# Will this change to a Trainium2 kernel pass its check?

The kernel runs 4 model parts in a row (eva02, gmlpl, whispd, pythia410) on the 8 cores of one Trainium2 chip. It is written with Tile and Bass and kept as a source tree under src/, which a build step joins into one file. The check builds it, runs it in the instruction-level simulator with the race detector on, and compares the outputs with a reference. The source before the change passes.

## The change

~~~diff
--- a/src/common/rows.py
+++ b/src/common/rows.py
@@ -1,6 +1,7 @@
 from concourse.mybir import AluOpType as Alu
 from concourse.mybir import ActivationFunctionType as Act
 from src.common.section import wait
+from src.common.warm import warm
 def turn_slots(env, s, k, rows, dst, banks, cols, gain, bias, on_act, free=None):
     nc, n = env.nc, rows.shape[1]
     ready = []
@@ -10,6 +11,7 @@
         for b in range(n):
             tr = nc.tensor.transpose(ps[:, b * 128:(b + 1) * 128], rows[:, b, kt * 128:(kt + 1) * 128], k.ident[:])
         t = s.pe(tr)
+        warm(env, s, k, 1)
         g, o = cols(gain, kt), cols(bias, kt)
         if kt in on_act:
             wait(nc.scalar, t)
--- a/src/eva02/attention.py
+++ b/src/eva02/attention.py
@@ -91,7 +91,7 @@
                 self.maximum(0)
                 self.exponential(0)
                 self.scores(1)
-                warm(self.env, self.s, self.k, 6)
+                warm(self.env, self.s, self.k, 8)
             if r + 1 < self.n:
                 self.maximum(r + 1)
                 self.exponential(r + 1)
@@ -121,7 +121,7 @@
         s.keep([a, b], w.part, self.env.arena.pairs[pair])
     def finish(self):
         self.run(self.n + 1 - self.round)
-        warm(self.env, self.s, self.k, 3)
+        warm(self.env, self.s, self.k, 5)
         for i in range(self.w.n):
             self.out(i)
 
--- a/src/eva02/own.py
+++ b/src/eva02/own.py
@@ -11,7 +11,7 @@
     ps = env.arena.pair(pair, 512, w.own)
     ticks = sum_rows(env, s, k, ps, w.land, w.own, w.n, 16, bias=p.brow[0][:], residual=w.xo, free=free)
     s.keep(ticks[-1], w.land, w.xo, p.brow[0], k.picks[16][0], k.ident, k.ones)
-    warm(env, s, k, 8)
+    warm(env, s, k, 12)
     t = row_stats(env, s, w.ln, [(ps[:, h, :], ticks[h]) for h in range(2)], c.EPS)
     for h in range(2):
         wait(nc.scalar, w.ln.read[h])
@@ -25,7 +25,7 @@
     ps = env.arena.pair(pair, 512, w.own)
     ticks = sum_rows(env, s, k, ps, w.land, w.own, w.n, 16, bias=p.brow[1][:], free=free)
     s.keep(ticks[-1], w.land, p.brow[1], k.picks[16][0], k.ones)
-    warm(env, s, k, 10)
+    warm(env, s, k, 14)
     out = []
     for h in range(2):
         wait(nc.vector, ticks[h])
--- a/src/pythia410/attention.py
+++ b/src/pythia410/attention.py
@@ -11,6 +11,7 @@
     for i in range(3):
         tr = nc.tensor.transpose(ps[:, i, :], p.qkv[:, i, :], k.ident[:c.B, :c.B])
     t = s.pe(tr)
+    warm(env, s, k, 3)
     flat, step = p.qd[:].rearrange("p b n -> p (b n)"), 2 * c.B + 1
     wait(nc.vector, t)
     for h in range(2):
@@ -37,7 +38,7 @@
     wait(nc.vector, e)
     wait(nc.vector, s.dve(nc.vector.reciprocal(p.sum[:], p.sum[:])))
     u = s.dve(nc.vector.tensor_scalar(out=p.p[:], in0=p.p[:], scalar1=p.sum[:], scalar2=None, op0=Alu.mult))
-    warm(env, s, k, 10)
+    warm(env, s, k, 12)
     pt, pn = env.arena.bank16(banks[1], n), env.arena.bank16(banks[2], n, 1)
     wait(nc.tensor, u)
     t0 = s.pe(nc.tensor.transpose(pt, p.p[:, 0:c.PAST], k.ident[:n, :n]))
--- a/src/pythia410/project.py
+++ b/src/pythia410/project.py
@@ -2,6 +2,7 @@
 from concourse.mybir import ActivationFunctionType as Act
 from src.common.norm import row_apply, row_stats
 from src.common.section import wait
+from src.common.warm import warm
 from src.pythia410 import config as c
 def enter(env, s, p, k, y, pair, free=None):
     nc = env.nc
@@ -53,6 +54,7 @@
         mm = nc.tensor.matmul(ps, lhsT=p.ha[:, kt, :], rhs=p.wqkv[:, kt].rearrange("p a n -> p (a n)"), start=False, stop=kt == c.KT - 1)
     t = s.pe(mm)
     s.keep(t, p.ha, p.wqkv, p.bqkv, k.ones)
+    warm(env, s, k, 8)
     heads = ps[:, 0:256].rearrange("p (h e) -> p h e", h=4)
     out = p.qkv[:, 0:2, :].rearrange("p a (h e) -> p (a h) e", h=2)
     lo, hi = heads[:, :, 0:n], heads[:, :, n:2 * n]
--- a/src/pythia410/steps.py
+++ b/src/pythia410/steps.py
@@ -10,7 +10,7 @@
         warm(env, s, k, idle)
         t = p.cols.turn(env, k.ident, s)
         u = project.enter(env, s, p, k, y, 0)
-        warm(env, s, k, 12)
+        warm(env, s, k, 16)
         ha, hm = project.activations(env, s, p, k, (4, 6), u, t)
         got = project.qkv(env, s, p, k, 2, ha)
         u, v = attention.place(env, s, p, k, 4, got, ha)
--- a/src/schedule.py
+++ b/src/schedule.py
@@ -29,7 +29,7 @@
 CHUNKS = list(range(pc.B // pc.CHUNK))
 def program(env, k, stream, e, g, w, q):
     ea, eb, ga, gb = e.w["a"], e.w["b"], g.w["a"], g.w["b"]
-    pa, pb = Pipeline(env, e, k, "a", 1), Pipeline(env, e, k, "b", 1)
+    pa, pb = Pipeline(env, e, k, "a", 2), Pipeline(env, e, k, "b", 2)
     e.cols2.clear(env)
     w.cols.clear(env)
     eload.first(env, e, stream)
@@ -44,9 +44,8 @@
     k.select(env)
     with meet(env, "a", ea.rows[:]) as m:
         eva.attend(env, pb, 4)
-        eva.own_rows(env, k, e, "a", pb, idle=2)
+        eva.own_rows(env, k, e, "a", pb)
         m.gather(ea.xn[:], SPREAD, a=16)
-    gload.weights(env, g, stream, after=ea.x1)
     with meet(env, "b", eb.land[:]) as m:
         eva.attend(env, pb)
         m.scatter(eb.part[:], a=16)
@@ -54,27 +53,32 @@
     with meet(env, "a", ea.st_all[:]) as m:
         eva.gate(env, k, e, "a")
         m.gather(ea.st_rows[:], STATS)
-    wload.weights_early(env, w, stream, after=ea.ht)
-    whisp.source_turn(env, k, w)
-    with meet(env, "a", ea.land[:]) as m:
-        eva.down(env, k, e, "a")
-        m.scatter(ea.part[:], a=16)
+    gload.weights(env, g, stream, after=ea.ht)
     with meet(env, "b", eb.rows[:]) as m:
         eva.own_rows(env, k, e, "b", 2)
         m.gather(eb.xn[:], SPREAD, a=16)
+    with meet(env, "a", ea.land[:]) as m:
+        eva.down(env, k, e, "a", idle=4)
+        m.scatter(ea.part[:], a=16)
+    wload.attention_weights(env, w, stream, after=ea.mv)
+    eva.gate(env, k, e, "b", [0])
     with meet(env, "a", ga.rows[:], env.y0[0:2]) as m:
-        eva.finish(env, k, e, "a", 1, idle=4)
+        eva.finish(env, k, e, "a", 2)
         gmlp.norm_rows(env, g, "a", ea.out)
         m.gather(ga.xn[:], SPREAD, a=16)
         m.gather(ea.out[:], TO_DRAM, a=16)
+    eva.gate(env, k, e, "b", [1])
+    gmlp.ahead(env, k, g)
     with meet(env, "a", ga.st_all[:]) as m:
-        gmlp.ahead(env, k, g)
-        gmlp.project_in(env, k, g, "a", main=False, idle=6)
+        gmlp.project_in(env, k, g, "a", main=False)
         m.gather(ga.st_rows[:], STATS)
+    wload.ffn_weights(env, w, stream, after=ga.ht)
+    wenter.residual_rows(env, w)
     eva.store(env, ea)
-    wenter.residual_rows(env, w)
     gmlp.project_main(env, k, g, "a")
-    whisp.source_keys(env, k, w)
+    with meet(env, "b", eb.st_all[:]) as m:
+        eva.gate(env, k, e, "b", [2])
+        m.gather(eb.st_rows[:], STATS)
     with meet(env, "a", w.land[:, 0, :], ga.land[:]) as m:
         gmlp.mix(env, k, g, "a")
         m.scatter(g.part3[:], whisp.TO_OWNERS, a=wc.OWN)
@@ -83,44 +87,44 @@
     with meet(env, "a", w.xb[:]) as m:
         whisp.enter_rows(env, k, w, g.bout, 0)
         m.gather(w.y1[:], whisp.TO_ALL)
-    eva.gate(env, k, e, "b", [0])
+    whisp.source_turn(env, k, w)
     with meet(env, "a", w.mg[:]) as m:
         whisp.self_attend(env, k, w)
         m.gather(w.mix[:], STATS)
-    with meet(env, "b", eb.st_all[:]) as m:
-        eva.gate(env, k, e, "b", [1, 2])
-        m.gather(eb.st_rows[:], STATS)
-    whisp.source_values(env, k, w)
-    wload.weights_late(env, w, stream)
-    gmlp.finish(env, k, g, "a", ea.out, 1)
+    whisp.source_keys(env, k, w)
+    whisp.source_values(env, k, w, range(3))
+    with meet(env, "b", eb.land[:]) as m:
+        eva.down(env, k, e, "b", [0])
+        whisp.source_values(env, k, w, range(3, 6))
+        wload.output_weights(env, w, stream)
+        eva.down(env, k, e, "b", [1, 2])
+        m.scatter(eb.part[:], a=16)
     with meet(env, "a", w.pays[:], env.y1[0:2]) as m:
         whisp.cross_attend(env, k, w)
         m.scatter(w.pay[:], "R (S a) n -> S a R n", a=wc.OWN)
+        gmlp.finish(env, k, g, "a", ea.out, 1)
         m.gather(ga.out[:], TO_DRAM, a=16)
     gmlp.store(env, ga)
-    eva.down(env, k, e, "b", [0])
     with meet(env, "a", w.xn[:]) as m:
         whisp.join(env, k, w)
         m.gather(w.xn2[:], whisp.TO_ALL)
-    with meet(env, "b", eb.land[:]) as m:
-        eva.down(env, k, e, "b", [1, 2])
-        m.scatter(eb.part[:], a=16)
-    with meet(env, "a", w.land[:, 0, :]) as m:
-        whisp.feed_forward(env, k, w)
-        m.scatter(w.pd[:], whisp.TO_OWNERS, a=wc.OWN)
     with meet(env, "b", gb.rows[:], env.y0[2:5]) as m:
         eva.finish(env, k, e, "b", 1)
         gmlp.norm_rows(env, g, "b", eb.out)
         m.gather(gb.xn[:], SPREAD, a=16)
         m.gather(eb.out[:], TO_DRAM, a=16)
-    pload.keys(env, q, stream, CHUNKS[:3])
+    pload.keys(env, q, stream, CHUNKS[:3], after=w.cmixt)
+    with meet(env, "a", w.land[:, 0, :]) as m:
+        whisp.feed_forward(env, k, w)
+        m.scatter(w.pd[:], whisp.TO_OWNERS, a=wc.OWN)
+    eva.store(env, eb)
+    with meet(env, "b", gb.st_all[:]) as m:
+        gmlp.project_in(env, k, g, "b", main=False)
+        m.gather(gb.st_rows[:], STATS)
     with meet(env, "a", w.y[:]) as m:
         whisp.finish(env, k, w)
         m.gather(w.y2own[:], whisp.TO_ALL)
-    eva.store(env, eb)
-    with meet(env, "b", gb.st_all[:]) as m:
-        gmlp.project_in(env, k, g, "b")
-        m.gather(gb.st_rows[:], STATS)
+    gmlp.project_main(env, k, g, "b")
     pythia.turn_keys(env, k, q, CHUNKS[:3])
     pload.keys(env, q, stream, CHUNKS[3:])
     with meet(env, "b", gb.land[:]) as m:
@@ -130,18 +134,18 @@
     pload.weights(env, q, stream)
     pload.values(env, q, stream)
     pcache.prepare(env, q)
-    with meet(env, "b", env.y1[2:4]) as m:
-        gmlp.finish(env, k, g, "b", eb.out, 1)
-        m.gather(gb.out[:], TO_DRAM, a=16)
-    gmlp.store(env, gb)
     pythia.turn_keys(env, k, q, CHUNKS[3:])
     with meet(env, "a", q.land[:, 0, :]) as m:
         pythia.tokens(env, k, q, w.y)
         m.scatter(q.part[:], whisp.TO_OWNERS, a=pc.OWN)
+    with meet(env, "b", env.y1[2:4]) as m:
+        gmlp.finish(env, k, g, "b", eb.out, 1)
+        m.gather(gb.out[:], TO_DRAM, a=16)
     whisp.store(env, w)
     with meet(env, "a", q.y[:]) as m:
         pythia.finish(env, k, q)
         m.gather(q.yown[:], whisp.TO_ALL)
+    gmlp.store(env, gb)
     pythia.store(env, q)
 def run(tc, ins, outs):
     env = Env(tc, ins, outs, ZONES)
--- a/src/whispd/load.py
+++ b/src/whispd/load.py
@@ -8,15 +8,15 @@
         [(p.mem, p.mem[:], s("whispd_mem").rearrange("(i p) d -> p i d", p=128))],
         [(p.wckv, p.wckv[:, :, i, :], by_k(env, n)) for i, n in enumerate(("ck", "cv"))],
         p.cols.loads() + [(p.bv, p.bv[:, i, :], s("whispd_b_" + n).unsqueeze(0)) for i, n in enumerate(("v", "cv"))])
-def weights_early(env, p, stream, after=None):
+def attention_weights(env, p, stream, after=None):
     s = env.src
     stream.load(
         [(p.wqkv, p.wqkv[:, :, i, :], by_k(env, n)) for i, n in enumerate(("k", "q", "v"))],
-        [(p.brow[i], p.brow[i][:], s("whispd_b_" + n).unsqueeze(0)) for i, n in enumerate(("o", "co", "down"))],
         [(p.wcq, p.wcq[:], by_k(env, "cq"))],
-        [(p.wup, p.wup[:], by_k(env, "up"))],
-        [(p.wdown, p.wdown[:], by_k(env, "down"))], after=after)
-def weights_late(env, p, stream, after=None):
+        [(p.brow[i], p.brow[i][:], s("whispd_b_" + n).unsqueeze(0)) for i, n in enumerate(("o", "co", "down"))], after=after)
+def ffn_weights(env, p, stream, after=None):
+    stream.load([(p.wup, p.wup[:], by_k(env, "up"))], [(p.wdown, p.wdown[:], by_k(env, "down"))], after=after)
+def output_weights(env, p, stream, after=None):
     stream.load([(p.wo, p.wo[:], by_k(env, "o"))], [(p.wco, p.wco[:], by_k(env, "co"))], after=after)
 def mask(env, p):
     nc = env.nc
--- a/src/whispd/source.py
+++ b/src/whispd/source.py
@@ -31,12 +31,12 @@
         out.append(s.dve(nc.vector.tensor_scalar(out=p.ckt[g][:].rearrange("p (h n) -> p h n", h=2), in0=ps, scalar1=p.cols(f"b_ck{g}"), scalar2=None, op0=Alu.add)))
         s.keep(out[-1], p.ckt[g], env.arena.pairs[pairs[g]])
     return out
-def values(env, s, p, k, banks, free=None):
+def values(env, s, p, k, banks, tiles):
     nc = env.nc
     out = []
-    for i in range(c.ST):
-        ps = env.arena.bank(banks[i % 2], c.COLS)
-        wait(nc.tensor, free if i < 2 else out[i - 2])
+    for n, i in enumerate(tiles):
+        ps = env.arena.bank(banks[n % 2], c.COLS)
+        wait(nc.tensor, out[n - 2] if n > 1 else None)
         nc.tensor.matmul(ps, lhsT=k.ones[:], rhs=p.bv[:, 1, :], start=True, stop=False)
         for kt in range(c.KT):
             mm = nc.tensor.matmul(ps, lhsT=p.memt[:, kt, i * 128:(i + 1) * 128], rhs=p.wckv[:, kt, 1, :], start=False, stop=kt == c.KT - 1)
--- a/src/whispd/steps.py
+++ b/src/whispd/steps.py
@@ -19,9 +19,9 @@
     with Section(env, "whisp_source_k") as s:
         s.keep(source.keys(env, s, p, (0, 1), None), p.cols.cols)
         s.keep(s.now("pe"), p.wckv, p.memt)
-def source_values(env, k, p):
+def source_values(env, k, p, tiles):
     with Section(env, "whisp_source_v") as s:
-        source.values(env, s, p, k, (4, 5))
+        source.values(env, s, p, k, (4, 5), tiles)
 def enter_rows(env, k, p, bias, pair, idle=0):
     with Section(env, "whisp_enter") as s:
         warm(env, s, k, idle)
@@ -29,6 +29,7 @@
 def self_attend(env, k, p, idle=0):
     with Section(env, "whisp_self") as s:
         warm(env, s, k, idle)
+        warm(env, s, k, 14)
         t = row_norm(env, s, [p.ln[0]], [(p.xb[:], p.xn[:], None)], c.EPS)
         s.keep(t, p.xb)
         ready = turn(env, s, p, k, p.xn, p.ht, (4, 6), "g_a", "b_a", t)
@@ -43,7 +44,7 @@
         ps = a.pair(0, 384, c.T)
         ticks = back(env, s, k, ps, c.T, p.mixt, p.wo, p.brow[0], [(k.ident[:c.T, :c.T], p.xb)], u)
         s.keep(ticks[-1], p.mixt, p.wo, p.brow[0], p.xb, k.ones)
-        warm(env, s, k, 10)
+        warm(env, s, k, 14)
         t, low = norm_sum(env, s, p.ln[1], ps, ticks, p.hi, p.lo, p.xn)
         ready = turn(env, s, p, k, p.xn, p.ht, (4, 6), "g_c", "b_c", t)
         s.keep(ready, p.xn)
@@ -54,13 +55,14 @@
     a = env.arena
     with Section(env, "whisp_join") as s:
         warm(env, s, k, idle)
+        warm(env, s, k, 12)
         t = cross_attention.join(env, s, p)
         u = cross_attention.turn_mix(env, s, p, k, 4, t)
         ps = a.pair(0, 384, c.OWN)
         mine = k.own[c.OWN][:]
         ticks = back(env, s, k, ps, c.OWN, p.cmixt, p.wco, p.brow[1], [(mine, p.hi), (mine, p.lo)], u)
         s.keep(ticks[-1], p.cmixt, p.wco, p.brow[1], p.hi, p.lo, k.own[c.OWN], k.ones)
-        warm(env, s, k, 10)
+        warm(env, s, k, 14)
         t, low = norm_sum(env, s, p.ln[2], ps, ticks, p.oh, p.ol, p.xn2)
         s.keep(t, p.xn2)
         s.keep(low, a.pairs[0])
@@ -70,6 +72,7 @@
         ready = turn(env, s, p, k, p.xn, p.ht, (4, 6), "g_m", "b_m", None)
         s.keep(s.now("pe"), p.xn)
         hid = ffn.up(env, s, p, (0, 1, 2), ready)
+        warm(env, s, k, 2)
         ffn.down_partial(env, s, p, 2, hid, ready)
         s.keep(hid, env.arena.pairs[0], env.arena.pairs[1])
 def finish(env, k, p, idle=0):
~~~

## Review

The diff moves many loads and sections in src/schedule.py and splits the whispd loads into attention_weights, ffn_weights and output_weights. Starting from that hunk: what order of sections, loads and memory zones did src/schedule.py hold before the change?

~~~text
$ cat -n src/schedule.py | sed -n '1,80p'
1	from concourse import mybir
2	from concourse.mybir import dt
3	from src.common.constants import Constants
4	from src.common.env import Env
5	from src.common.exchange import SPREAD, STATS, meet
6	from src.common.stream import Stream
7	from src.eva02 import config as ec
8	from src.eva02 import load as eload
9	from src.eva02 import steps as eva
10	from src.eva02.attention import Pipeline
11	from src.eva02.plan import Plan as EvaPlan
12	from src.gmlpl import config as gc
13	from src.gmlpl import load as gload
14	from src.gmlpl import steps as gmlp
15	from src.gmlpl.plan import Plan as GmlpPlan
16	from src.pythia410 import cache as pcache
17	from src.pythia410 import config as pc
18	from src.pythia410 import load as pload
19	from src.pythia410 import steps as pythia
20	from src.pythia410.plan import Plan as PythiaPlan
21	from src.whispd import config as wc
22	from src.whispd import enter as wenter
23	from src.whispd import load as wload
24	from src.whispd import steps as whisp
25	from src.whispd.plan import Plan as WhispPlan
26	ZONES = (("const", 1792), ("front", 43520), ("main", 22528), ("wave_a", 33856), ("wave_b", 44288), ("side", 58496), ("link", 8192))
27	ORDERED = {mybir.EngineType.PE, mybir.EngineType.Activation, mybir.EngineType.DVE, mybir.EngineType.Pool}
28	TO_DRAM = "R (b a) d -> S b (R a) d"
29	CHUNKS = list(range(pc.B // pc.CHUNK))
30	def program(env, k, stream, e, g, w, q):
31	    ea, eb, ga, gb = e.w["a"], e.w["b"], g.w["a"], g.w["b"]
32	    pa, pb = Pipeline(env, e, k, "a", 1), Pipeline(env, e, k, "b", 1)
33	    e.cols2.clear(env)
34	    w.cols.clear(env)
35	    eload.first(env, e, stream)
36	    wload.mask(env, w)
37	    eload.second(env, e, stream)
38	    wload.source(env, w, stream)
39	    eva.project(env, k, e)
40	    eload.third(env, e, stream)
41	    with meet(env, "a", ea.land[:]) as m:
42	        eva.attend(env, pa)
43	        m.scatter(ea.part[:], a=16)
44	    k.select(env)
45	    with meet(env, "a", ea.rows[:]) as m:
46	        eva.attend(env, pb, 4)
47	        eva.own_rows(env, k, e, "a", pb, idle=2)
48	        m.gather(ea.xn[:], SPREAD, a=16)
49	    gload.weights(env, g, stream, after=ea.x1)
50	    with meet(env, "b", eb.land[:]) as m:
51	        eva.attend(env, pb)
52	        m.scatter(eb.part[:], a=16)
53	    eva.columns(env, k, e)
54	    with meet(env, "a", ea.st_all[:]) as m:
55	        eva.gate(env, k, e, "a")
56	        m.gather(ea.st_rows[:], STATS)
57	    wload.weights_early(env, w, stream, after=ea.ht)
58	    whisp.source_turn(env, k, w)
59	    with meet(env, "a", ea.land[:]) as m:
60	        eva.down(env, k, e, "a")
61	        m.scatter(ea.part[:], a=16)
62	    with meet(env, "b", eb.rows[:]) as m:
63	        eva.own_rows(env, k, e, "b", 2)
64	        m.gather(eb.xn[:], SPREAD, a=16)
65	    with meet(env, "a", ga.rows[:], env.y0[0:2]) as m:
66	        eva.finish(env, k, e, "a", 1, idle=4)
67	        gmlp.norm_rows(env, g, "a", ea.out)
68	        m.gather(ga.xn[:], SPREAD, a=16)
69	        m.gather(ea.out[:], TO_DRAM, a=16)
70	    with meet(env, "a", ga.st_all[:]) as m:
71	        gmlp.ahead(env, k, g)
72	        gmlp.project_in(env, k, g, "a", main=False, idle=6)
73	        m.gather(ga.st_rows[:], STATS)
74	    eva.store(env, ea)
75	    wenter.residual_rows(env, w)
76	    gmlp.project_main(env, k, g, "a")
77	    whisp.source_keys(env, k, w)
78	    with meet(env, "a", w.land[:, 0, :], ga.land[:]) as m:
79	        gmlp.mix(env, k, g, "a")
80	        m.scatter(g.part3[:], whisp.TO_OWNERS, a=wc.OWN)
~~~

The lines gave the order: weights_early at line 57 and source_turn at line 58 stood before eva.down of "a", and the zones sit at line 26. The import at line 25 names src/whispd/plan.py. Where does that plan place wqkv, wup, wdown, wo, wco, wckv and memt, and who shares those bytes?

~~~text
$ cat -n src/whispd/plan.py | sed -n '1,80p'
1	from src.common.arena import BF16, F32
2	from src.common.columns import Columns
3	from src.common.norm import NormBuffers
4	from src.whispd import config as c
5	class Plan:
6	    def __init__(self, env, k):
7	        a, s = env.arena, env.src
8	        t = a["side"].take
9	        self.wckv = t("w_wckv", [128, c.KT, 2, c.COLS])
10	        self.wqkv = t("w_wqkv", [128, c.KT, 3, c.COLS])
11	        self.wcq = t("w_wcq", [128, c.KT, c.COLS])
12	        self.wup = t("w_wup", [128, c.KT, c.FF])
13	        self.wdown = t("w_wdown", [128, c.FK, c.D])
14	        self.ckt = [t(f"w_ckt{g}", [n, c.SRC]) for g, (_, n) in enumerate(c.GROUPS)]
15	        self.cv = t("w_cv", [128, c.ST, c.COLS])
16	        self.bv = t("w_bv", [1, 2, c.COLS])
17	        self.brow = [t(f"w_brow{i}", [1, c.D]) for i in range(3)]
18	        self.mask = t("w_mask", [c.T, c.T])
19	        self.pay = t("w_pay", [c.T, c.PAY], F32)
20	        at = a["side"].at
21	        self.pd = t("w_pd", [c.T, c.D])
22	        self.y2own = t("w_y2own", [c.OWN, c.D])
23	        a["side"].rewind(at)
24	        self.hi = t("w_hi", [c.T, c.D])
25	        self.lo = t("w_lo", [c.T, c.D])
26	        at = a["side"].at
27	        self.mem = t("w_mem", [128, c.ST, c.D])
28	        self.memt = t("w_memt", [128, c.KT, c.SRC])
29	        end = a["side"].at
30	        a["side"].rewind(at)
31	        self.wo = t("w_wo", [128, c.KT, c.D])
32	        self.wco = t("w_wco", [128, c.KT, c.D])
33	        assert a["side"].at == end
34	        self.hid = t("w_hid", [128, c.FK, c.T])
35	        self.land = t("w_land", [c.T, 1, c.D])
36	        vec = [(n, s("whispd_" + n), 128) for n in ("g_a", "b_a", "g_c", "b_c", "g_m", "b_m", "b_up")]
37	        for n in ("b_q", "b_k", "b_cq", "b_ck"):
38	            vec += [(f"{n}{g}", env.ins["whispd_" + n][x:x + m], m) for g, (x, m) in enumerate(c.GROUPS)]
39	        self.cols = Columns(env, a["side"], "w", 6, vec)
40	        self.tokens(env, k)
41	    def tokens(self, env, k):
42	        zone = env.arena["main"]
43	        zone.rewind(env.main_free)
44	        t = zone.take
45	        at = zone.at
46	        self.mix = t("w_mix", [c.HALF, c.COLS])
47	        zone.rewind(at)
48	        self.pays = t("w_pays", [c.OWN, 8, c.PAY], F32)
49	        zone.rewind(at)
50	        self.x0 = t("w_x0", [c.OWN, c.D])
51	        self.y1 = t("w_y1", [c.OWN, c.D])
52	        self.xn2 = t("w_xn2", [c.OWN, c.D])
53	        at = zone.at
54	        self.y = t("w_y", [c.T, c.D])
55	        zone.rewind(at)
56	        self.xb = t("w_xb", [c.T, c.D])
57	        self.xn = t("w_xn", [c.T, c.D])
58	        self.ln = [NormBuffers(zone, f"w_ln{i}", n, c.D, k.power) for i, n in enumerate((c.T, c.T, c.OWN))]
59	        self.ht = t("w_ht", [128, c.KT, c.T])
60	        self.q = [t(f"w_q{g}", [n, c.T]) for g, (_, n) in enumerate(c.GROUPS)]
61	        self.kt = [t(f"w_kt{g}", [n, c.T]) for g, (_, n) in enumerate(c.GROUPS)]
62	        self.v = t("w_v", [c.T, c.COLS])
63	        self.neg = t("w_neg", [c.T, c.HEADS], F32)
64	        self.sum = t("w_sum", [c.T, c.HEADS], F32)
65	        self.p = t("w_p", [c.HALF, c.HEADS, c.T])
66	        self.pt = t("w_pt", [c.T, c.HEADS, c.HALF])
67	        self.mixt = t("w_mixt", [128, c.KT, c.T])
68	        self.cmixt = t("w_cmixt", [128, c.KT, c.OWN])
69	        self.oh = t("w_oh", [c.OWN, c.D])
70	        self.ol = t("w_ol", [c.OWN, c.D])
71	        self.fm = t("w_fm", [c.OWN, 4, 24], F32)
72	        zone = env.arena["wave_a"]
73	        t, start = zone.take, zone.at
74	        self.mg = t("w_mg", [c.HALF, 8, c.COLS])
75	        zone.rewind(start)
76	        self.cp = [t(f"w_cp{h}", [c.T, c.SRC]) for h in range(2)]
77	        zone.rewind(start)
78	        self.cmix = t("w_cmix", [c.OWN, 2, c.D])
79	        self.cpt = [t(f"w_cpt{h}", [128, c.ST, c.T]) for h in range(2)]
80	        zone.rewind(start)
~~~

The plan rewinds at line 30, so w_wo and w_wco lie over w_mem and w_memt (lines 27-33), while wup and wdown have side bytes of their own in the lines printed. The diff moves the new output_weights just behind source_values of range(3, 6). Which keeps do the turn, keys and values bodies of src/whispd/source.py register for mem, memt, wckv, bv and cv?

~~~text
$ cat -n src/whispd/source.py | sed -n '1,60p'
1	from concourse.mybir import AluOpType as Alu
2	from src.common.section import wait
3	from src.whispd import config as c
4	def turn_memory(env, s, p, k, banks, free=None):
5	    nc = env.nc
6	    done = []
7	    for kt in range(c.KT):
8	        ps = env.arena.bank16(banks[kt % len(banks)], c.SRC)
9	        wait(nc.tensor, free if kt < len(banks) else done[kt - len(banks)])
10	        for i in range(c.ST):
11	            tr = nc.tensor.transpose(ps[:, i * 128:(i + 1) * 128], p.mem[:, i, kt * 128:(kt + 1) * 128], k.ident[:])
12	        t = s.pe(tr)
13	        if kt % 2:
14	            wait(nc.scalar, t)
15	            done.append(s.act(nc.scalar.copy(p.memt[:, kt, :], ps)))
16	        else:
17	            wait(nc.vector, t)
18	            done.append(s.dve(nc.vector.tensor_copy(p.memt[:, kt, :], ps)))
19	    s.keep(t, p.mem, k.ident)
20	    return done
21	def keys(env, s, p, pairs, ready, free=None):
22	    nc = env.nc
23	    out = []
24	    wait(nc.tensor, ready, free)
25	    for g, (x, m) in enumerate(c.GROUPS):
26	        ps = env.arena.pair(pairs[g], 384, m)
27	        for h in range(2):
28	            for kt in range(c.KT):
29	                mm = nc.tensor.matmul(ps[:, h, :], lhsT=p.wckv[:, kt, 0, x:x + m], rhs=p.memt[:, kt, h * 384:(h + 1) * 384], start=kt == 0, stop=kt == c.KT - 1)
30	        wait(nc.vector, s.pe(mm))
31	        out.append(s.dve(nc.vector.tensor_scalar(out=p.ckt[g][:].rearrange("p (h n) -> p h n", h=2), in0=ps, scalar1=p.cols(f"b_ck{g}"), scalar2=None, op0=Alu.add)))
32	        s.keep(out[-1], p.ckt[g], env.arena.pairs[pairs[g]])
33	    return out
34	def values(env, s, p, k, banks, free=None):
35	    nc = env.nc
36	    out = []
37	    for i in range(c.ST):
38	        ps = env.arena.bank(banks[i % 2], c.COLS)
39	        wait(nc.tensor, free if i < 2 else out[i - 2])
40	        nc.tensor.matmul(ps, lhsT=k.ones[:], rhs=p.bv[:, 1, :], start=True, stop=False)
41	        for kt in range(c.KT):
42	            mm = nc.tensor.matmul(ps, lhsT=p.memt[:, kt, i * 128:(i + 1) * 128], rhs=p.wckv[:, kt, 1, :], start=False, stop=kt == c.KT - 1)
43	        t = s.pe(mm)
44	        wait(nc.scalar, t)
45	        out.append(s.act(nc.scalar.copy(p.cv[:, i, :], ps)))
46	    s.keep(t, p.memt, p.wckv, k.ones, p.bv)
47	    s.keep(out[-1], p.cv, *env.arena.homes(banks))
48	    return out
~~~

The import at line 6 of src/schedule.py names src/common/stream.py, whose load carries the new after arguments and the output_weights load over mem and memt. What does Stream.load wait for before its DMAs write a tile, and on which queue do they stand?

~~~text
$ cat -n src/common/stream.py | sed -n '1,50p'
1	RING = 12
2	class Stream:
3	    def __init__(self, env, ring=RING):
4	        self.env = env
5	        self.sems = [env.tc.alloc_semaphore(f"load_{i}") for i in range(ring)]
6	        self.next = 0
7	        self.queues = {"sp": env.nc.sync, "act": env.nc.scalar}
8	    def load(self, *groups, queue="sp", after=None):
9	        issue = self.queues[queue]
10	        done = {}
11	        with self.env.tc.tile_critical(name="load", done=done):
12	            if after is not None:
13	                issue.keepalive_nop([issue.lower_ap(after[:])])
14	            for group in groups:
15	                sem = self.sems[self.next % len(self.sems)]
16	                self.next += 1
17	                count = 0
18	                for _, out, src in group:
19	                    issue.dma_start(out=out, in_=src).then_inc(sem, 16)
20	                    count += 16
21	                done[(sem, count)] = list({id(t): t[:] for t, _, _ in group}.values())
22	                if after is not None:
23	                    done[(sem, count)].append(after[:])
24	                    after = None
~~~

Stream.load puts its DMAs under tile_critical on the sync queue by default (queue="act" selects the scalar queue), takes semaphores in turn from a ring of 12 and lists the written tiles, and an after tile if given, in done (lines 7-24). values keeps memt and cv once per call at source.py:46-47. The import at source.py:2 names section: what do keep, the section exit and wait do, and does keep cover a tile per instruction or per section?

~~~text
$ cat -n src/common/section.py | sed -n '1,75p'
1	from collections import namedtuple
2	Tick = namedtuple("Tick", "line n")
3	class Line:
4	    def __init__(self, tc, name, step=1):
5	        self.sem, self.step, self.n = tc.alloc_semaphore(name), step, 0
6	    def mark(self, inst):
7	        inst.then_inc(self.sem, self.step)
8	        self.n += self.step
9	        return Tick(self, self.n)
10	    @property
11	    def now(self):
12	        return Tick(self, self.n)
13	def flat(ticks):
14	    for t in ticks:
15	        if isinstance(t, (list, tuple)) and not isinstance(t, Tick):
16	            yield from flat(t)
17	        elif t is not None:
18	            yield t
19	def wait(engine, *ticks):
20	    top = {}
21	    for t in flat(ticks):
22	        if t.n > top.get(t.line, 0):
23	            top[t.line] = t.n
24	    for line, n in top.items():
25	        engine.wait_ge(line.sem, n)
26	class Section:
27	    def __init__(self, env, name):
28	        self.env, self.name, self.done = env, name, {}
29	        self.lines, self.kept = env.lines, {}
30	    def __enter__(self):
31	        for line in self.lines.values():
32	            line.n = 0
33	        self.guard = self.env.tc.tile_critical(name=self.name, done=self.done)
34	        self.guard.__enter__()
35	        return self
36	    def __exit__(self, *error):
37	        if error[0] is None:
38	            for (_, line), (tensor, n) in self.kept.items():
39	                self.done.setdefault((line.sem, n), []).append(tensor[:])
40	            for line in self.lines.values():
41	                if line.n:
42	                    self.done.setdefault((line.sem, line.n), [])
43	        return self.guard.__exit__(*error)
44	    def pe(self, inst):
45	        return self.lines["pe"].mark(inst)
46	    def act(self, inst):
47	        return self.lines["act"].mark(inst)
48	    def dve(self, inst):
49	        return self.lines["dve"].mark(inst)
50	    def pool(self, inst):
51	        return self.lines["pool"].mark(inst)
52	    def now(self, name):
53	        return self.lines[name].now
54	    def keep(self, ticks, *tensors):
55	        for tick in flat([ticks]):
56	            for tensor in tensors:
57	                key = tensor.name, tick.line
58	                if tick.n > self.kept.get(key, (None, 0))[1]:
59	                    self.kept[key] = tensor, tick.n
~~~

Section collects per tensor and line the highest tick into done and restarts line counts at zero on entry (lines 30-42). The diff adds warm to turn_slots, qkv and self_attend, so its bank matters. What PSUM bank does warm write, and how does the arena hold the banks?

~~~text
$ grep -rnE 'def |take|bank|pair|warm|matmul|overlap|alloc|rewind|home' src/common
src/common/norm.py:5:def chunks(n, most=512):
src/common/norm.py:11:    def __init__(self, zone, name, rows, n, power):
src/common/norm.py:15:        self.st = zone.take(f"{name}_st", [rows, parts, STATS], F32)
src/common/norm.py:16:        self.mv = zone.take(f"{name}_mv", [rows, 2], F32)
src/common/norm.py:17:def power(env, s, x, eps, power, ready):
src/common/norm.py:22:def row_stats(env, s, buf, src, eps, ready=None):
src/common/norm.py:37:def row_apply(env, s, buf, out, src, ready, free=None):
src/common/norm.py:43:def row_norm(env, s, bufs, jobs, eps):
src/common/warm.py:2:def warm(env, s, k, n):
src/common/warm.py:7:        mm = env.nc.tensor.matmul(env.arena.bank(BANK), lhsT=k.ident[:], rhs=from_ident, start=True, stop=True)
src/common/warm.py:9:    s.keep(t, k.ident, *env.arena.homes([BANK]))
src/common/section.py:4:    def __init__(self, tc, name, step=1):
src/common/section.py:5:        self.sem, self.step, self.n = tc.alloc_semaphore(name), step, 0
src/common/section.py:6:    def mark(self, inst):
src/common/section.py:11:    def now(self):
src/common/section.py:13:def flat(ticks):
src/common/section.py:19:def wait(engine, *ticks):
src/common/section.py:27:    def __init__(self, env, name):
src/common/section.py:30:    def __enter__(self):
src/common/section.py:36:    def __exit__(self, *error):
src/common/section.py:44:    def pe(self, inst):
src/common/section.py:46:    def act(self, inst):
src/common/section.py:48:    def dve(self, inst):
src/common/section.py:50:    def pool(self, inst):
src/common/section.py:52:    def now(self, name):
src/common/section.py:54:    def keep(self, ticks, *tensors):
src/common/arena.py:8:    def __init__(self, nc, name, start, end):
src/common/arena.py:10:    def take(self, name, shape, dtype=BF16):
src/common/arena.py:16:        tensor = self.nc.alloc_sbuf_tensor_at(name, list(shape), dtype, offset=self.at)
src/common/arena.py:20:    def rewind(self, to=None):
src/common/arena.py:23:    def __init__(self, nc, zones):
src/common/arena.py:26:        self.slab = nc.alloc_sbuf_tensor("arena", [128, TOP - nc.sbuf_base], U8)
src/common/arena.py:32:        self.pairs = [nc.alloc_psum_tensor(f"banks{i}", [128, 1 + (i < 3), 512], F32) for i in range(5)]
src/common/arena.py:33:    def __getitem__(self, name):
src/common/arena.py:35:    def span(self, name, first, last):
src/common/arena.py:38:    def homes(self, banks):
src/common/arena.py:39:        return [self.pairs[i] for i in sorted({HOME[b] for b in banks})]
src/common/arena.py:40:    def bank(self, i, n=512, rows=128):
src/common/arena.py:41:        return self.pairs[HOME[i]][:rows, i % 2 if i < 6 else 0, :n]
src/common/arena.py:42:    def bank16(self, i, n=1024, rows=128):
(86 lines in all)
~~~

The grep showed that warm issues matmuls into BANK and keeps ident and the homes of BANK (warm.py:7 and 9), and PSUM is shared through pairs; BANK's number was not shown. The diff interleaves the meet blocks anew and puts a load inside one. From the import at src/schedule.py:5: which semaphores and landing guards do meet, scatter and gather use?

~~~text
$ cat -n src/common/exchange.py | sed -n '1,80p'
1	from contextlib import contextmanager
2	from src.common.env import GROUPS
3	SCATTER = "R (S a) b n -> S (R a) b n"
4	SPREAD = "R (b a) n -> S (R a) b n"
5	STATS = "R p f -> S p R f"
6	class Meeting:
7	    def __init__(self, cc, dsts):
8	        self.cc, self.left = cc, list(zip(dsts, cc.sems))
9	    def send(self, src, **word):
10	        dst, sem = self.left.pop(0)
11	        inc = self.cc.remote_dma_broadcast_einops(dst, src, remote_sem=sem, **word)
12	        self.cc.wait_inc(sem, inc, acquire=[dst])
13	    def gather(self, src, pattern, **sizes):
14	        self.send(src, repeat=pattern, sizes=sizes or None)
15	    def scatter(self, src, pattern=SCATTER, **sizes):
16	        self.send(src, rearrange=pattern, sizes=sizes)
17	@contextmanager
18	def meet(env, stream, *dsts):
19	    with env.tc.collective(replica_groups=GROUPS, shared_outs=list(dsts), sems=len(dsts), stream=stream) as cc:
20	        yield Meeting(cc, dsts)
~~~

Each meet opens one collective on a named stream with shared_outs landings (exchange.py:18-20); engines stay in the library, not shown. The diff now runs gmlp.finish of "a" behind cross_attend, and w_cp, w_cpt and w_cmix lie in wave_a (whispd/plan.py:72-79). From the import at src/schedule.py:15: where do the ga and gb tiles lie relative to these?

~~~text
$ cat -n src/gmlpl/plan.py | sed -n '1,80p'
1	from concourse import bass
2	from src.common.arena import BF16, F32
3	from src.common.columns import Columns
4	from src.common.norm import NormBuffers, STATS
5	from src.gmlpl import config as c
6	class Plan:
7	    def __init__(self, env, k):
8	        a, s = env.arena, env.src
9	        t = a["front"].take
10	        self.win = t("g_win", [128, c.KT, 2, c.CH])
11	        self.wout = t("g_wout", [128, c.CK, c.D])
12	        self.wpos = t("g_wpos", [128, c.TILES, c.TOKENS])
13	        self.wt = t("g_wt", [128, c.TILES, c.TOKENS])
14	        self.gs = t("g_gs", [128, c.CH])
15	        self.bs = t("g_bs", [128, c.CH])
16	        self.v = [t(f"g_v{i}", [128, c.CH]) for i in range(c.TILES)]
17	        t = a["link"].take
18	        self.bv = t("g_bv", [1, c.CH])
19	        self.bpos = t("g_bpos", [1, c.TOKENS])
20	        self.bout = t("g_bout", [1, c.D])
21	        me = env.rank_on(env.nc.sync)
22	        vec = [(n, s("gmlpl_" + n + "0"), 128) for n in ("g_a", "b_a")]
23	        vec += [("b_u", env.ins["gmlpl_b_in0"][bass.ds(me * c.CH, c.CH)], 128)]
24	        self.cols = Columns(env, a["link"], "g", 6, vec)
25	        for w in c.WAVES:
26	            a["wave_" + w].rewind()
27	        self.w = {w: Wave(env, a["wave_" + w], k, w) for w in c.WAVES}
28	        self.part3 = a["wave_a"].take("g_part3", [96, c.D])
29	class Wave:
30	    def __init__(self, env, zone, k, w):
31	        t, n = zone.take, len(c.WAVES[w])
32	        self.name, self.tiles, self.n = w, c.WAVES[w], n
33	        self.tokens = slice(self.tiles[0] * 128, self.tiles[-1] * 128 + 128)
34	        self.part = t(f"g_part_{w}", [128, n, c.D])
35	        self.xn = t(f"g_xn_{w}", [c.OWN, c.D])
36	        self.out = t(f"g_out_{w}", [c.OWN, c.D])
37	        self.ln = NormBuffers(zone, f"g_ln_{w}", c.OWN, c.D, k.power)
38	        self.rows = t(f"g_rows_{w}", [128, n, c.D])
39	        self.ht = t(f"g_ht_{w}", [128, c.KT, n * 128])
40	        self.land = t(f"g_land_{w}", [128, n, c.D])
41	        self.u = t(f"g_u_{w}", [128, c.CK, n * 128])
42	        self.vst = t(f"g_vst_{w}", [128, n, STATS], F32)
43	        self.st_rows = t(f"g_str_{w}", [n * STATS, 128], F32)
44	        self.st_all = t(f"g_sta_{w}", [n * STATS, 8, 128], F32)
45	        self.mv = t(f"g_mv_{w}", [128, n, 2], F32)
~~~

The gmlp waves are taken from rewound wave zones and g_part3 is taken behind wave_a's (plan.py:25-28); whether w_mg starts behind it hangs on build order, still open. The diff loads pythia keys before feed_forward and runs pythia.tokens before gmlp.finish of "b". From the import at src/schedule.py:20: which zones do the pythia tiles share with w and gb?

~~~text
$ cat -n src/pythia410/plan.py | sed -n '1,80p'
1	from src.common.arena import BF16, F32
2	from src.common.columns import Columns
3	from src.common.norm import NormBuffers
4	from src.pythia410 import config as c
5	class Plan:
6	    def __init__(self, env, k):
7	        a, s = env.arena, env.src
8	        t = a["wave_b"].take
9	        self.kt = t("p_kt", [128, c.B, c.KEYS])
10	        self.kc = [t(f"p_kc{i}", [128, c.CHUNK, c.COLS]) for i in range(c.RING)]
11	        self.qd = a["wave_a"].take("p_qd", [128, c.B, 2 * c.B])
12	        a["front"].rewind()
13	        t = a["front"].take
14	        self.vc = t("p_vc", [128, c.B, c.COLS])
15	        self.wqkv = t("p_wqkv", [128, c.KT, 3, c.COLS])
16	        self.wo = t("p_wo", [128, c.D])
17	        self.wup = t("p_wup", [128, c.KT, c.FF])
18	        self.wdown = t("p_wdown", [128, c.FK, c.D])
19	        self.bqkv = t("p_bqkv", [1, 3, c.COLS])
20	        self.cs = t("p_cs", [c.B, 2, c.ROT])
21	        self.tab = t("p_tab", [c.B, 2, 4, c.ROT])
22	        self.hid = t("p_hid", [128, c.FK, c.B])
23	        self.ha = t("p_ha", [128, c.KT, c.B])
24	        self.hm = t("p_hm", [128, c.KT, c.B])
25	        self.ln = NormBuffers(a["front"], "p_ln", c.B, c.D, k.power)
26	        vec = [(n, s("pythia410_" + n), 128) for n in ("g_a", "b_a", "g_m", "b_m", "b_up")]
27	        self.cols = Columns(env, a["front"], "p", 6, vec)
28	        a["wave_a"].rewind()
29	        t = a["wave_a"].take
30	        self.brow = [t(f"p_brow{i}", [1, c.D]) for i in range(2)]
31	        self.x = t("p_x", [c.B, c.D])
32	        self.xn = t("p_xn", [c.B, c.D])
33	        self.rt = t("p_rt", [c.B, 4, 4, c.ROT], F32)
34	        self.qkv = t("p_qkv", [c.B, 3, c.COLS])
35	        self.vt = t("p_vt", [128, c.B])
36	        self.neg = t("p_neg", [2 * c.B, 1], F32)
37	        self.sum = t("p_sum", [2 * c.B, 1], F32)
38	        self.p = t("p_p", [2 * c.B, c.KEYS])
39	        self.pt = t("p_pt", [128, 2 * c.B])
40	        self.pn = t("p_pn", [1, 2 * c.B])
41	        self.new = t("p_new", [128, c.B], F32)
42	        self.mixt = t("p_mixt", [128, c.B])
43	        self.part = t("p_part", [c.B, c.D])
44	        self.land = t("p_land", [c.B, 1, c.D])
45	        self.yown = t("p_yown", [c.OWN, c.D])
46	        self.y = t("p_y", [c.B, c.D])
~~~

p_kt and p_kc are taken from wave_b without a rewind, p_qd likewise in wave_a, while wave_a and front are rewound for the rest (pythia410/plan.py:8-29), so build order and eb.out's home decide. From the diff's calls and Pipeline's changed argument: which signatures, plan order, main_free, BANK value and home of ea.out and eb.out does src/ hold?

~~~text
$ grep -rnE 'def (gate|down|project_in|project_main|ahead|finish|own_rows|attend|store)\(|main_free|self\.out =|BANK =|HOME =|class Pipeline|def __init__\(self, env, (e|p|k|w)|Plan\(env|\.round|self\.mv =' src
src/gmlpl/output.py:22:def own_rows(env, s, p, k, w, x, pair, free=None):
src/gmlpl/plan.py:7:    def __init__(self, env, k):
src/gmlpl/plan.py:36:        self.out = t(f"g_out_{w}", [c.OWN, c.D])
src/gmlpl/plan.py:45:        self.mv = t(f"g_mv_{w}", [128, n, 2], F32)
src/gmlpl/steps.py:7:def ahead(env, k, p):
src/gmlpl/steps.py:17:def project_in(env, k, p, wave, idle=0, main=True):
src/gmlpl/steps.py:30:def project_main(env, k, p, wave):
src/gmlpl/steps.py:52:def finish(env, k, p, wave, x, pair):
src/gmlpl/steps.py:56:def store(env, w):
src/schedule.py:154:        e, g, w = EvaPlan(env, k), GmlpPlan(env, k), WhispPlan(env, k)
src/schedule.py:155:        q = PythiaPlan(env, k)
src/common/norm.py:16:        self.mv = zone.take(f"{name}_mv", [rows, 2], F32)
src/common/warm.py:1:BANK = 7
src/common/arena.py:6:HOME = (0, 0, 1, 1, 2, 2, 3, 4)
src/whispd/self_attention.py:23:def attend(env, s, p, k, keys, queries, values):
src/whispd/plan.py:6:    def __init__(self, env, k):
src/whispd/plan.py:43:        zone.rewind(env.main_free)
src/whispd/steps.py:75:def finish(env, k, p, idle=0):
src/whispd/steps.py:88:def store(env, p):
src/whispd/enter.py:9:def own_rows(env, s, p, k, bias, pair, free=None):
src/whispd/cross_attention.py:7:def attend(env, s, p, k, queries):
src/pythia410/output.py:20:def down(env, s, p, pair, ready, free=None):
src/pythia410/output.py:38:def finish(env, s, p, k, pair):
src/pythia410/plan.py:6:    def __init__(self, env, k):
src/pythia410/steps.py:22:def finish(env, k, p, idle=0):
src/pythia410/steps.py:26:def store(env, p):
src/eva02/config.py:21:def own_rows(wave):
src/eva02/plan.py:6:    def __init__(self, env, k):
src/eva02/plan.py:26:        env.main_free = a["main"].at
src/eva02/plan.py:61:        self.mv = t(f"e_mv_{w}", [128, n, 2], F32)
src/eva02/plan.py:63:        self.out = env.arena["link"].take(f"e_out_{w}", [own, c.D])
src/eva02/steps.py:46:def attend(env, pipe, rounds=None):
src/eva02/steps.py:50:def own_rows(env, k, p, wave, pair, idle=0):
src/eva02/steps.py:54:def gate(env, k, p, wave, slots=None, idle=0):
src/eva02/steps.py:70:def down(env, k, p, wave, slots=None, idle=0):
src/eva02/steps.py:85:def finish(env, k, p, wave, pair, idle=0):
src/eva02/steps.py:89:def store(env, w):
src/eva02/attention.py:8:class Pipeline:
src/eva02/attention.py:9:    def __init__(self, env, p, k, wave, warmers=0):
src/eva02/attention.py:14:        self.round, self.turn, self.pair_of = 0, 0, []
(43 lines in all)
~~~

BANK is 7, home pair 4; build order is e, g, w, q (schedule.py:154-155); e_out comes from link (eva02/plan.py:63); Pipeline's changed argument is warmers. From the warm call the diff adds to turn_slots and to qkv: which code in src/ can have live data in bank 7, and how do slots reach eva's gate and down bodies?

~~~text
$ grep -rnE 'turn_slots|\b7\b|bank16?\(|pairs\[4\]|in slots|slots\)|slots =|start=.*slot' src
src/gmlpl/steps.py:2:from src.common.rows import turn_slots
src/gmlpl/steps.py:21:        ready = turn_slots(env, s, k, w.rows, w.ht, (4, 5, 6), p.cols, "g_a", "b_a", (1, 3, 5))
src/gmlpl/spatial.py:9:        ps = env.arena.bank16(banks[j % len(banks)], n)
src/common/warm.py:1:BANK = 7
src/common/arena.py:42:    def bank16(self, i, n=1024, rows=128):
src/common/rows.py:4:def turn_slots(env, s, k, rows, dst, banks, cols, gain, bias, on_act, free=None):
src/common/rows.py:8:        ps = env.arena.bank16(banks[kt % len(banks)], n * 128)
src/common/columns.py:28:        ps = env.arena.bank16(self.bank, self.n)
src/whispd/self_attention.py:41:    pt = a.bank16(4, c.HEADS * c.HALF, c.T).rearrange("p (h t) -> p h t", h=c.HEADS)
src/whispd/self_attention.py:61:    ps = env.arena.bank16(bank, c.KT * c.T).rearrange("p (k h t) -> p k h t", k=c.KT, h=2)
src/whispd/source.py:8:        ps = env.arena.bank16(banks[kt % len(banks)], c.SRC)
src/whispd/block.py:13:        ps = env.arena.bank16(bank, len(kts) * rows).rearrange("p (k r) -> p k r", r=rows)
src/whispd/cross_attention.py:24:        pt = a.bank16(4 + h % 2, c.ST * c.T).rearrange("p (s t) -> p s t", s=c.ST)
src/whispd/cross_attention.py:74:    ps = env.arena.bank16(bank, c.KT * c.OWN).rearrange("p (k t) -> p k t", k=c.KT)
src/pythia410/project.py:28:        ps = env.arena.bank16(bank, c.KT * c.B).rearrange("p (k b) -> p k b", k=c.KT)
src/pythia410/attention.py:9:    ps = env.arena.bank16(bank, 3 * c.B).rearrange("p (a b) -> p a b", a=3)
src/pythia410/attention.py:41:    pt, pn = env.arena.bank16(banks[1], n), env.arena.bank16(banks[2], n, 1)
src/pythia410/cache.py:9:        ps = env.arena.bank16(banks[n % len(banks)], c.CHUNK * 128).rearrange("p (b s) -> p b s", b=c.CHUNK)
src/eva02/front.py:38:            ps = self.env.arena.bank16(i, c.TOKENS)
src/eva02/front.py:59:        tr = nc.tensor.transpose(a.bank16(kt, c.TOKENS)[:, i * 128:(i + 1) * 128], p.xn[i][:, kt * 128:(kt + 1) * 128], k.ident[:])
src/eva02/front.py:72:        ps, g, b = a.bank16(kt, c.TOKENS), p.cols("g_a", kt), p.cols("b_a", kt)
src/eva02/front.py:146:    return s.act(nc.scalar.copy(p.v[:, 4, :], a.bank(7, 128)))
src/eva02/steps.py:2:from src.common.rows import turn_slots
src/eva02/steps.py:37:        s.keep(vdone, p.v, pairs[3], pairs[4])
src/eva02/steps.py:56:    slots = range(w.n) if slots is None else slots
src/eva02/steps.py:60:        if 0 in slots:
src/eva02/steps.py:61:            ready = turn_slots(env, s, k, w.rows, w.ht, (4, 5, 6), p.cols2, "g_m", "b_m", (1, 3, 5))
src/eva02/steps.py:65:        for i in slots:
src/eva02/steps.py:67:        if w.n - 1 in slots:
src/eva02/steps.py:72:    slots = range(w.n) if slots is None else slots
src/eva02/steps.py:76:        if 0 in slots:
src/eva02/steps.py:79:            warm(env, s, k, 7)
src/eva02/steps.py:83:        for i in slots:
src/eva02/attention.py:17:        self.scored, self.top, self.expd, self.normed, self.turned, self.copied, self.valued = ({} for _ in range(7))
src/eva02/attention.py:55:        pt = self.env.arena.bank16(4 + u % 2, c.TOKENS)
src/eva02/attention.py:63:        pt = self.env.arena.bank16(4 + i, c.TOKENS)
src/eva02/ffn.py:35:        ps = a.bank16(banks[j], w.n * 128, c.FFW)
src/eva02/load.py:16:        for i, slot in enumerate(w.slots):
~~~

The grep put turn_slots on banks (4, 5, 6) in both callers, off bank 7; explicit bank 7 use appeared in eva02/front.py:146, and eva gate loops over slots with a tail at slot w.n - 1 (steps.py:56-67). From gmlpl/steps.py:17-56: does project_in with main=False leave PSUM data or ticks that project_main needs, and what does the moved finish touch?

~~~text
$ cat -n src/gmlpl/steps.py | sed -n '1,62p'
1	from src.common import shared_stats
2	from src.common.rows import turn_slots
3	from src.common.section import Section
4	from src.common.warm import warm
5	from src.gmlpl import config as c
6	from src.gmlpl import enter, output, project, spatial
7	def ahead(env, k, p):
8	    pairs = env.arena.pairs
9	    with Section(env, "gmlp_ahead") as s:
10	        t = p.cols.turn(env, k.ident, s)
11	        s.keep(t, pairs[3], p.cols.cols)
12	        done = spatial.turn_positions(env, s, p, k, (4, 5))
13	        s.keep(done[-2:], pairs[2])
14	def norm_rows(env, p, wave, x):
15	    with Section(env, f"gmlp_enter_{wave}") as s:
16	        s.keep(enter.norm_own(env, s, p.w[wave], x[:c.OWN, :c.D]), x)
17	def project_in(env, k, p, wave, idle=0, main=True):
18	    w, pairs = p.w[wave], env.arena.pairs
19	    with Section(env, f"gmlp_in_{wave}") as s:
20	        warm(env, s, k, idle)
21	        ready = turn_slots(env, s, k, w.rows, w.ht, (4, 5, 6), p.cols, "g_a", "b_a", (1, 3, 5))
22	        s.keep(ready, p.cols.cols)
23	        s.keep(ready[-3:], pairs[2], pairs[3])
24	        st, used = project.gate_half(env, s, p, k, w, ready)
25	        s.keep(used, pairs[0])
26	        t = shared_stats.turn_out(env, s, k, w.vst, w.st_rows, 6, st, ready)
27	        s.keep(t, pairs[3])
28	        if main:
29	            s.keep(project.main_half(env, s, p, w, (2, 3, 4), ready), pairs[1], pairs[2])
30	def project_main(env, k, p, wave):
31	    with Section(env, f"gmlp_main_{wave}") as s:
32	        s.keep(project.main_half(env, s, p, p.w[wave], (2, 3, 4)), *env.arena.pairs[1:3])
33	def mix(env, k, p, wave, idle=0):
34	    w, pairs = p.w[wave], env.arena.pairs
35	    with Section(env, f"gmlp_mix_{wave}") as s:
36	        warm(env, s, k, idle)
37	        ps_done, mv = shared_stats.collect(env, s, k, w.st_all, w.mv, w.n, 6, c.EPS)
38	        s.keep(ps_done, pairs[3])
39	        warm(env, s, k, 8)
40	        normed = spatial.norm_gate(env, s, p, w, mv)
41	        mixed = spatial.mix(env, s, p, k, w, (4, 5, 6), normed, ps_done)
42	        s.keep(mixed, pairs[2], pairs[3], w.u)
43	        if wave == "a":
44	            t = output.partial(env, s, p, w, slice(1, 192, 2), 96, 0, p.part3, mixed)
45	            s.keep(t, p.part3)
46	def partials(env, k, p, wave):
47	    w = p.w[wave]
48	    with Section(env, f"gmlp_partials_{wave}") as s:
49	        for i in range(w.n):
50	            t = output.partial(env, s, p, w, slice(i * 128, (i + 1) * 128), 128, 1 - i, w.part[:, i, :], [None] * c.CK)
51	            s.keep(t, w.part)
52	def finish(env, k, p, wave, x, pair):
53	    with Section(env, f"gmlp_out_{wave}") as s:
54	        output.own_rows(env, s, p, k, p.w[wave], x[:c.OWN, :c.D], pair)
55	        s.keep(s.now("pe"), x)
56	def store(env, w):
57	    rows = slice(w.tokens.start, w.tokens.stop)
58	    env.nc.sync.dma_start(out=env.outs[1][rows, :].rearrange("(i p) d -> i p d", p=128), in_=env.y1[w.tiles[0]:w.tiles[-1] + 1])
~~~

The lines show project_in with main=False keeps pairs[0], pairs[2] and pairs[3], and project_main opens its own Section without ready ticks, so no tick crosses; finish keeps x. Not read: the library's handling of done and collectives, eva's gate body, main_half. Does the check agree that the reordered kernel still passes?

## Verdict

1. The change reorders sections, meets and loads, splits values, splits gate "b" into three parts instead of two, and adds warm matmuls.
2. Weightiest risk: w_wo and w_wco lie over w_mem and w_memt (whispd/plan.py:26-33), and output_weights now follows the second values section. Both values sections and source_keys stand ahead of that load in program order. Each values section keeps memt at its own last PE tick (source.py:43-46) and cv at its last copy (47). That the library turns done into the DMA's wait was not read; likely.
3. Inside one values section, out[n - 2] guards the third tile's bank; the section boundary is guarded by the kept homes (line 47).
4. Warm writes bank 7, home pair 4 (warm.py:1, arena.py:6). turn_slots uses banks 4, 5, 6 in gmlpl/steps.py:21 and eva02/steps.py:61, so no overwrite there.
5. gmlp.finish "a" after cross_attend: w_mg, w_cp and w_cpt begin behind g_part3 (gmlpl/plan.py:25-28, whispd/plan.py:72-80, schedule.py:154), so ga survives. gmlp.finish "b" after tokens: e_out lies in link (eva02/plan.py:63), p_kt behind gb in wave_b.
6. The regrouped whispd weight loads stay seven groups (5 + 2 before, 3 + 2 + 2 now; the groups of wload.source are untouched), so they take as many ring positions as before; reuse in the library stays open.
7. Both meet streams keep their own order. Open: the load nested in a collective, and eva gate with slot 2 alone. Both weigh less than the closed ones.

Forecast: passes.

## The check

~~~text
tile_stack_eva02_gmlpl_whispd_pythia410.py: 48 modules, 2304 lines
Relative error of output 0 in the simulator: 5.332e-03
Relative error of output 1 in the simulator: 6.440e-03
Relative error of output 2 in the simulator: 7.941e-03
Relative error of output 3 in the simulator: 8.376e-03
1 passed
~~~

## What the pass rests on

The check answered that the changed kernel passes, with all four outputs compared. Of the lines read, the overlay of w_wco on w_memt rests on output_weights following the second values section in src/schedule.py. Does the check reject the kernel when those two lines change places, and with which message?

In src/schedule.py output_weights stands behind source_values of range(3, 6). Since w_wo and w_wco share the bytes of w_mem and w_memt (src/whispd/plan.py:26-33), this order keeps w_memt alive until the last matmul of values has read it. With the two lines swapped, the load of w_wco comes first in program order, so the matmuls of source.py:42 should read w_memt where w_wco was written last. The kernel should fail with a bad read: the check that a read finds bytes last written through its own tensor likely names w_memt and w_wco.

~~~diff
--- a/src/schedule.py
+++ b/src/schedule.py
@@ -95,8 +95,8 @@
     whisp.source_values(env, k, w, range(3))
     with meet(env, "b", eb.land[:]) as m:
         eva.down(env, k, e, "b", [0])
+        wload.output_weights(env, w, stream)
         whisp.source_values(env, k, w, range(3, 6))
-        wload.output_weights(env, w, stream)
         eva.down(env, k, e, "b", [1, 2])
         m.scatter(eb.part[:], a=16)
     with meet(env, "a", w.pays[:], env.y1[0:2]) as m:
~~~

Forecast: bad read. The simulator should stop at a values matmul of the second section that reads w_memt, with a "potentially conflicting with" message that likely names w_wco; likely no deadlock and no race report comes first.

~~~text
tile_stack_eva02_gmlpl_whispd_pythia410.py: 48 modules, 2304 lines
E   concourse.bass_interp.WorkerFailure: Worker process crashed during simulation: 1 (exit code 1), 2 (exit code 1), 6 (exit code 1), 8 (exit code 1)
E   Worker 1 raised RuntimeError: Attempt to read data for sbuf tensor timed_kernel/w_memt_271 (id: 171) accessed memory that's potentially conflicting with
E     - timed_kernel/w_wco_273 (debug: Some(OpDebugInfo(OpDebugInfoData { op_name: None, tensorizer_id: None, filename: Some("tile_stack_eva02_gmlpl_whispd_pythia410.py"), lineno: Some(103), bass_funcname: Some("common_arena__Zone.take"), kernel_name: Some("test_tile_stack_eva02_gmlpl_whispd_pythia410:timed_kernel"), 
E    [len(self.mem_ids) = 250]
E   caused by RuntimeError: in instruction I-2409: OpDebugInfo(OpDebugInfoData { op_name: None, tensorizer_id: None, filename: Some("tile_stack_eva02_gmlpl_whispd_pythia410.py"), lineno: Some(2034), bass_funcname: Some("whispd_source__values"), kernel_name: Some("test_tile_stack_eva02_gmlpl_whispd_pythia410:timed_kernel"), 
E   (The other workers' errors are in this exception's `raised`, and on stderr.)
1 failed
~~~

## Why

In src/whispd/plan.py, w_wo and w_wco take the bytes of w_mem and w_memt. The changed src/schedule.py splits source_values into range(3) and range(3, 6) and places output_weights, which loads w_wo and w_wco on the sync queue, behind the second part. That kernel passed. With just those two lines swapped, worker 1 raised a "potentially conflicting with" error in whispd_source__values: the read of w_memt met w_wco. The runs do not isolate the keep of memt in source.py, the added warm matmuls or the other moved sections. In these runs, loading w_wco after the last values matmuls that read w_memt held, before and after the change, and loading it ahead of the last three tiles' matmuls failed.

Read before the verdict: src/schedule.py:1-80, src/whispd/plan.py:1-80, src/whispd/source.py:1-60, src/common/stream.py:1-50, src/common/section.py:1-75, src/common/exchange.py:1-80, src/gmlpl/plan.py:1-80, src/pythia410/plan.py:1-80, src/gmlpl/steps.py:1-62.
